# Will this change to a Trainium2 kernel pass its check?

The kernel runs 3 model parts in a row (qformer, siglip, santa) on the 8 cores of one Trainium2 chip. It is written with Tile and Bass and kept as a source tree under src/, which a build step joins into one file. The check builds it, runs it in the instruction-level simulator with the race detector on, and compares the outputs with a reference. The source before the change passes.

## The change

~~~diff
--- a/src/common/order.py
+++ b/src/common/order.py
@@ -53,6 +53,9 @@
         for line, n in marks:
             more = [whole(t) for t in tensors if id(t) not in self.fixed]
             self.done.setdefault((self.lines[line], n), []).extend(more)
+    def tail(self, *engines):
+        for engine in engines:
+            self.mark(engine, self.engines[engine].nop())
     def rest(self, *tensors):
         self.keep([*self.count.items()], *tensors)
     def banks(self, marks, *numbers):
--- a/src/qformer/layer.py
+++ b/src/qformer/layer.py
@@ -30,14 +30,14 @@
         s.keep([marks[2]], plan.q_a, plan.q_b, plan.k_a, plan.k_b)
         s.keep([marks[2]], plan.v, plan.p, plan.pT)
         s.rest(plan.cols_self, *plan.soft.tensors, consts.eye, consts.ones)
+        s.tail("act", "dve")
     wires.push("mix1", lambda rank: [(half_mates(rank), plan.all1[:, rank // 2, :], plan.mix1[:, :])], 4)
 KEYS = range(0, 3), range(3, 11)
 KEYS_BANK = 2
 def source_rows(kit, plan, stream):
     with section(kit, "source_rows") as s:
-        touched = touch(s, 3, plan.w_o[:, 5, 0:384])
         started = close.residual(s, FIRST, plan.b_o, plan.x)
-        pace(s, 4, 5)
+        touch(s, 3, plan.w_o[:, 5, 0:384])
         tiles = (0, 2, "act"), (1, 3, "dve"), (2, 4, "act"), (3, 0, "dve")
         out = [source.turn(s, plan, *tiles[0])]
         gate = s.gate(("pe", s.count["pe"]))
@@ -76,6 +76,7 @@
         s.keep([paired, *projected], plan.all1)
         s.rest(plan.thirds, plan.xn, plan.w_o, plan.w_ck, plan.w_cv, plan.w_2, plan.memT)
         s.rest(plan.cols_a, *plan.stats.tensors, kit.consts.eye, kit.consts.power)
+        s.tail("act", "dve")
     for name in ("keys a", "keys b"):
         wires.swap(name, source.swap(plan, name))
 SCORES = (4, 0, 6)
@@ -123,6 +124,7 @@
         s.banks([mixed[1]], VALUES[1])
         s.keep([marks[2]], plan.cv, *plan.cpT)
         s.rest(plan.cols_a)
+        s.tail("act", "dve")
     wires.push("mix2", lambda rank: [(half_mates(rank), plan.all2[:, rank // 2, :], plan.mix2[:, :])], 4)
 def feed_forward(kit, plan, wires, stream, pack):
     consts, rows, sums, banks, spots = kit.consts, (0, 1), (4, 7), (5, 6), (0, 1)
@@ -163,6 +165,7 @@
         s.rest(pack.cols, plan.cols_c, *plan.stats.tensors, consts.eye, consts.power, consts.eye4, consts.ones, consts.ones4)
         s.keep([summed[1]], plan.hid_rows, plan.b_up)
         s.banks(normed[2:3], 2)
+        s.tail("act", "dve")
     wires.post("parts", [scatter(plan.parts[:, :], plan.part[:, :], "R (S r) n -> S (R r) n")])
 def hand_over(kit, plan, wires, stream, next_plan):
     consts = kit.consts
@@ -193,6 +196,7 @@
         s.banks([done], 0, 5, 6)
         s.rest(plan.rows, plan.wide, plan.y0, plan.g_m, plan.b_m, *plan.stats.tensors[:4])
         s.rest(consts.fold, consts.eye, consts.power)
+        s.tail("dve")
     wires.post("xn0", [gather(plan.all_xn0T[:, :, :], plan.xn0T[:, :], ROWS)])
     with section(kit, "behind_xn0") as s:
         gate = s.gate(delay=LEAVE)
--- a/src/santa/layer.py
+++ b/src/santa/layer.py
@@ -27,6 +27,7 @@
         s.keep([far], plan.own, plan.far)
         s.rest(received, plan.hT, plan.w, plan.b, pack.cols)
         s.rest(kit.consts.ones)
+        s.tail("dve")
     wires.post("qkv", [scatter(plan.received[:, :, :], plan.sent[:, :], "R (S b) n -> S b R n")])
 def attend(kit, plan, wires, stream):
     stream.batch("w_o of santa", kit.lines.opened + 1)
@@ -48,6 +49,7 @@
         s.banks(last[1:], 2)
         s.rest(plan.received, plan.q, plan.k, plan.k_row, plan.kT, plan.v, plan.p, plan.pT)
         s.rest(*plan.soft.tensors, kit.consts.eye)
+        s.tail("dve")
     wires.post("mix", [gather(plan.all_mix[:, :, :], plan.mix[:, :], ROWS)])
 def finish(kit, plan, wires, x):
     with section(kit, "santa_close") as s:
--- a/src/siglip/attention.py
+++ b/src/siglip/attention.py
@@ -65,10 +65,8 @@
     first = chain(s, wide, pairs(1, slice(c.HEAD, c.HEAD + 128)), turned[2:4], start=False)
     mixed = first, chain(s, thin, pairs(1, slice(c.HEAD + 128, 3 * c.HEAD)))
     return turned, exps, mixed
-def send_copies(s, plan, mixed):
-    kit = s.kit
-    copies = lambda tensor: tensor[:, :, :].rearrange("p (c i) n -> p c (i n)", i=2)
-    mix = lambda bank, n: kit.f32(bank)[:n, 0:256].unsqueeze(1).to_broadcast([n, 4, 256])
-    a = add_col(s, "dve", copies(plan.mix_a), mix(2, 128), plan.b_mix[0][:, :], mixed[:1])
-    return a, add_col(s, "act", copies(plan.mix_b), mix(3, c.THIN), plan.b_mix[1][:, :], mixed[1:])
+def finish(s, plan, mixed):
+    flat = lambda tensor: tensor[:, :, :].rearrange("p t n -> p (t n)")
+    a = add_col(s, "dve", flat(plan.mix_a), s.kit.f32(2)[:, 0:256], plan.b_mix[0][:, :], mixed[:1])
+    return a, add_col(s, "act", flat(plan.mix_b), s.kit.f32(3)[: c.THIN, 0:256], plan.b_mix[1][:, :], mixed[1:])
 
--- a/src/siglip/layer.py
+++ b/src/siglip/layer.py
@@ -1,5 +1,6 @@
 from src.common.exchange import gather, scatter
 from src.common.matmul import pace, preload, touch
+from src.common.mesh import half_mates
 from src.common.order import LEAVE, section
 from src.santa import config as after
 from src.santa import project
@@ -15,7 +16,7 @@
         touch(s, 0, plan.w_in[:, 0, 0, :])
         q_out, k_out, v_done, scored, gathered = attention.project(s, plan, received)
         turned, exps, mixed = attention.attend(s, plan, scored, v_done)
-        evacuated = attention.send_copies(s, plan, mixed)
+        evacuated = attention.finish(s, plan, mixed)
         s.keep(evacuated[:1], plan.mix_a)
         s.keep(evacuated[1:], plan.mix_b)
         for n, bank in ((0, 1), (2, 5), (3, 6)):
@@ -28,8 +29,13 @@
         s.rest(plan.xT, plan.w_in, plan.w_qkv, plan.pack.cols, plan.q, plan.k, plan.v, plan.p, plan.pT)
         s.rest(plan.b_heads, *plan.b_mix, *plan.soft.tensors)
         s.rest(kit.consts.eye)
-    thin = scatter(plan.all_b[:, :], plan.mix_b[:, :, :], "R i S n -> S (R i) n")
-    wires.post("mix3", [scatter(plan.all_a[:, :, :], plan.mix_a[:, :, :], "R p S n -> S p R n"), thin])
+        s.tail("act", "dve")
+    def sends(rank):
+        thin = plan.all_b[rank * c.THIN : (rank + 1) * c.THIN, :]
+        for t in range(2):
+            yield half_mates(t), plan.all_a[:, rank, :], plan.mix_a[:, t, :]
+            yield half_mates(t), thin, plan.mix_b[:, t, :]
+    wires.push("mix3", sends, 8)
 def feed_forward(kit, plan, wires, stream, all_y0):
     rows, sums, banks, spots = (5, 6, 7), (3, 4, 2), (0, 6, 1), (7, 5, 0)
     stream.batch("v of santa", kit.lines.opened + 1)
@@ -66,6 +72,7 @@
         s.rest(plan.x1, plan.xn, plan.hmT, plan.hid, plan.hid_rows, plan.b_up, plan.all_a, plan.all_b, plan.w_o, plan.w_thin, plan.w_up)
         s.rest(plan.w_down_a, plan.w_down_b, all_y0, plan.x, plan.b_o, plan.b_down, plan.pack.cols, *plan.stats.tensors)
         s.rest(kit.consts.eye, kit.consts.power, kit.consts.eye4, kit.consts.ones, kit.consts.ones4, kit.consts.zeros)
+        s.tail("act", "dve")
     wires.post("parts3", [scatter(plan.parts[:, :], plan.part[:, :], "R (S r) n -> S (R r) n")])
 def hand_over(kit, plan, wires, stream, next_plan):
     with section(kit, "siglip_fold") as s:
@@ -85,6 +92,7 @@
         s.banks([done], 5)
         s.rest(plan.y1, plan.wide, next_plan.w_kv, *plan.stats.tensors[:4])
         s.rest(kit.consts.fold, kit.consts.eye, kit.consts.power)
+        s.tail("act", "dve")
     wires.post("xn3", [gather(plan.all_xn3T[:, :, :], plan.xn3T[:, :], "R p n -> S p R n")])
     with section(kit, "siglip_widen") as s:
         s.keep([fold.widen(s, plan)], plan.y1_wide, plan.y1)
--- a/src/siglip/plan.py
+++ b/src/siglip/plan.py
@@ -26,7 +26,7 @@
             **lay("act", {"hid_rows": bf(128, c.HIDDEN)}),
             **lay("kv", {"s_xn": bf(128, c.DIM), "hmT": bf(128, c.TILES, c.HALF), "s_hid": bf(128, c.HIDDEN_TILES, c.HALF)}),
             **lay("row", {"x": bf(128, c.ONCE), "x1": bf(128, c.DIM), "wide": bf(16, c.DIM)}),
-            **lay("wire", {"s_mix_a": bf(128, 8, c.HALF), "s_mix_b": bf(c.THIN, 8, c.HALF), "s_all_a": bf(128, 8, c.HALF),
+            **lay("wire", {"s_mix_a": bf(128, 2, c.HALF), "s_mix_b": bf(c.THIN, 2, c.HALF), "s_all_a": bf(128, 8, c.HALF),
                            "s_all_b": bf(128, c.HALF), "s_part": bf(128, c.DIM), "s_parts": bf(128, c.DIM)}, at=22080),
             **lay("wire", {"xn3T": bf(128, 16 * c.TILES), "all_xn3T": bf(128, 8, 16 * c.TILES), "x2_cols": bf(128, 256),
                            "y1_wide": bf(16, 2048), "y1": bf(32, c.DIM)}),
~~~

## Review

The change adds s.tail nops, moves a touch in source_rows of src/qformer/layer.py, and turns siglip's mix3 scatter into a push. What do mark, keep, rest and gate do in src/common/order.py?

~~~text
$ cat -n src/common/order.py | sed -n '1,80p'
1	from contextlib import contextmanager
2	ENGINES = ("pe", "act", "dve", "pool")
3	RING = 8
4	LEAVE = 2400
5	VECTORS = 3
6	class Lines:
7	    def __init__(self, tc):
8	        names = [*ENGINES, *(f"load{k}" for k in range(RING)), *(f"vec{k}" for k in range(VECTORS))]
9	        self.semaphores = {name: tc.alloc_semaphore(name) for name in names}
10	        self.gate, self.opened = tc.alloc_semaphore("gate"), 0
11	def whole(tensor):
12	    return tensor[tuple(slice(None) for _ in tensor.shape)]
13	class Section:
14	    def __init__(self, kit, lines, done):
15	        self.kit, self.lines, self.done = kit, lines, done
16	        self.count, self.reached, self.first, self.fixed = {}, {}, None, {}
17	        self.engines = {"pe": kit.pe, "act": kit.act, "dve": kit.dve, "pool": kit.pool, "sp": kit.sp}
18	    def mark(self, line, ins, by=1):
19	        ins.then_inc(self.lines[line], by)
20	        self.count[line] = self.count.get(line, 0) + by
21	        self.first = self.first or (line, self.count[line])
22	        return line, self.count[line]
23	    def wait(self, engine, *marks):
24	        for mark in marks:
25	            line, n = mark
26	            if self.reached.get((engine, line), 0) < n:
27	                self.engines[engine].wait_ge(self.lines[line], n)
28	                self.reached[engine, line] = n
29	    def op(self, engine, after, call, *args, **kwargs):
30	        self.wait(engine, *after)
31	        return self.mark(engine, call(*args, **kwargs))
32	    def early(self, engine, *tensors, cols=None):
33	        for tensor in tensors:
34	            spot = tensor[(slice(0, 1),) * len(tensor.shape)]
35	            if engine == "act":
36	                zeros, more = self.kit.consts.zeros, {} if cols is None else {"bias": cols[0:1, :]}
37	                func = self.kit.ACT.Copy if cols is None else self.kit.ACT.Identity
38	                mark = self.op("act", (), self.kit.act.activation, spot, zeros[0:1, 0:1], func, **more)
39	                self.keep([mark], zeros)
40	            else:
41	                mark = self.op(engine, (), self.engines[engine].memset, spot, 0.0)
42	        self.wait(engine, mark)
43	    def gate(self, *marks, delay=0):
44	        self.wait("pool", *marks)
45	        lines = self.kit.lines
46	        self.kit.pool.nop(**({"cycle_cnt": delay} if delay else {})).then_inc(lines.gate, 1)
47	        lines.opened += 1
48	        return lines.opened
49	    def keep(self, marks, *tensors):
50	        for t in tensors:
51	            if id(t) in self.kit.fixed:
52	                self.fixed[id(t)] = t
53	        for line, n in marks:
54	            more = [whole(t) for t in tensors if id(t) not in self.fixed]
55	            self.done.setdefault((self.lines[line], n), []).extend(more)
56	    def rest(self, *tensors):
57	        self.keep([*self.count.items()], *tensors)
58	    def banks(self, marks, *numbers):
59	        self.keep(marks, *(self.kit.arena.banks[k] for k in numbers))
60	@contextmanager
61	def section(kit, name):
62	    done = {}
63	    with kit.tc.tile_critical(name=name, done=done):
64	        s = Section(kit, kit.lines.semaphores, done)
65	        yield s
66	        s.rest()
67	        if s.fixed:
68	            line, n = s.first
69	            done.setdefault((s.lines[line], n), []).extend(whole(t) for t in s.fixed.values())
~~~

Section.mark adds a semaphore increment at order.py lines 18 to 22, and rest at line 57 keeps tensors to the counts at that moment; line 66 adds an empty rest at the end of each section. The new siglip code uses wires.push with half_mates and a count of 8, where wires.post stood before, and imports half_mates from src.common.mesh. Which cores does it return for a given argument?

~~~text
$ cat -n src/common/mesh.py | sed -n '1,30p'
1	QUAD = ("core_a", "core_b")
2	EIGHTH = ("core_a", "core_b", "hbm")
3	CORES = 8
4	def half_mates(rank):
5	    return [2 * g + rank % 2 for g in range(4)]
6	SHARDS = {
7	    **{f"qformer_w_{n}": (None, QUAD) for n in ("q", "k", "v", "cq", "ck", "cv", "up")},
8	    **{f"qformer_b_{n}": (QUAD,) for n in ("q", "k", "v", "cq", "ck", "cv", "up")},
9	    "qformer_w_down": (QUAD, None),
10	    "qformer_mem": ("hbm", None),
11	    **{f"siglip_w_{n}": (None, EIGHTH) for n in ("q", "k", "v")},
12	    **{f"siglip_b_{n}": (EIGHTH,) for n in ("q", "k", "v")},
13	    "siglip_w_up": (None, QUAD),
14	    "siglip_b_up": (QUAD,),
15	    "siglip_w_down": (QUAD, None),
16	    **{f"santa_w_{n}": (None, EIGHTH) for n in ("q", "k", "v", "o")},
17	    **{f"santa_b_{n}": (EIGHTH,) for n in ("q", "k", "v", "o")},
18	    "santa_k_past": (EIGHTH, None, None, None),
19	    "santa_v_past": (EIGHTH, None, None, None),
20	}
~~~

mesh.py lines 4 to 5 give the four cores of the argument's parity, so half_mates(t) with t 0 and 1 covers 8 cores. The siglip layer file imports gather and scatter from src.common.exchange. How does that file issue a push or a post?

~~~text
$ cat -n src/common/exchange.py | sed -n '1,80p'
1	from concourse import bass, mybir
2	from concourse.libnrt import PhysicalAddress, get_dma_mask_from_physical, logical_to_physical_core_id
3	from src.common.mesh import CORES
4	GROUP = [list(range(CORES))]
5	NODE = 128
6	DIE, ALL_ENGINES = 4, 0xFFFF
7	class Exchange:
8	    def __init__(self, kit, posts):
9	        self.kit, self.posts = kit, posts
10	        shared = [ap for aps in posts.values() for ap in aps]
11	        self.context = kit.tc.collective(replica_groups=GROUP, shared_outs=shared, sems=len(posts))
12	        self.cc = self.context.__enter__()
13	        self.slots = dict(zip(posts, self.cc.sems, strict=True))
14	    def post(self, name, sends):
15	        total = 0
16	        for kind, dst, src, pattern, sizes in sends:
17	            form = {kind: pattern, "sizes": sizes}
18	            total += self.cc.remote_dma_broadcast_einops(dst, src, remote_sem=self.slots[name], **form)
19	        self.cc.wait_inc(self.slots[name], total, acquire=list(self.posts[name]))
20	    def push(self, name, sends, senders):
21	        slot = self.slots[name]
22	        for arm in self.kit.tc.SwitchCoreId([mybir.EngineType.Pool], n=NODE):
23	            rank, transfers = arm.logical % CORES, []
24	            far = self.route(arm.logical, arm.logical ^ DIE)["dma_engine_mask"]
25	            for mask, other in ((ALL_ENGINES & ~far, 0), (far, DIE)):
26	                pieces = []
27	                for ranks, dst, src in sends(rank):
28	                    there = [self.route(arm.logical, arm.logical - rank + r) for r in ranks if (r ^ rank) & DIE == other]
29	                    to = [bass.Dst(dst, rid=way["routing_id"], pnc=way["pid"], write_sem=slot.sem) for way in there]
30	                    pieces += [([src], [one]) for one in to]
31	                transfers.append(bass.RemoteDMATransfer(dma_engine_mask=mask, pieces=pieces))
32	            self.cc.remote_dma_fused(transfers)
33	        self.cc.wait_inc(slot, senders * bin(far).count("1"), acquire=list(self.posts[name]))
34	    def swap(self, name, sends):
35	        for arm in self.kit.tc.SwitchCoreId([mybir.EngineType.Pool], n=NODE):
36	            route = self.route(arm.logical, arm.logical ^ 1)
37	            for dst, src in sends:
38	                self.cc.remote_dma(dst, src, remote_sem=self.slots[name], **route)
39	            total = len(sends) * engines(route)
40	        self.cc.wait_inc(self.slots[name], total, acquire=list(self.posts[name]))
41	    def to_first(self, name, sends):
42	        slot = self.slots[name]
43	        for arm in self.kit.tc.SwitchCoreId([mybir.EngineType.Pool], n=NODE):
44	            rank = arm.logical % CORES
45	            for dst, src in sends(rank):
46	                self.cc.remote_dma(dst, src, remote_sem=slot, **self.route(arm.logical, arm.logical - rank))
47	            if rank == 0:
48	                total = sum(len(sends(r)) * engines(self.route(r, 0)) for r in range(CORES))
49	                self.cc.wait_inc(slot, total, acquire=list(self.posts[name]))
50	    def store_on_first(self, dst, src):
51	        for arm in self.kit.tc.SwitchCoreId([mybir.EngineType.SP], n=NODE):
52	            if arm.logical % CORES == 0:
53	                self.kit.sp.dma_start(dst, src)
54	    @staticmethod
55	    def route(here, there):
56	        source, target = logical_to_physical_core_id(here), logical_to_physical_core_id(there)
57	        address = PhysicalAddress.from_phys(target)
58	        mask = get_dma_mask_from_physical(source, target)
59	        return {"pid": address.pnc, "routing_id": address.rid, "dma_engine_mask": mask}
60	    def close(self):
61	        self.context.__exit__(None, None, None)
62	def engines(route):
63	    return bin(route["dma_engine_mask"]).count("1")
64	def gather(dst, src, pattern, **sizes):
65	    return "repeat", dst, src, pattern, sizes
66	def scatter(dst, src, pattern, **sizes):
67	    return "rearrange", dst, src, pattern, sizes
~~~

exchange.py line 33 expects senders times the far mask's bit count, while lines 27 to 30 build one piece per pair of source and destination; the new sends yields two such pairs per receiver. Where does lib describe the fused call and its semaphore counting?

~~~text
$ grep -rnE 'def remote_dma_fused|class RemoteDMATransfer|one increment|increments? .*(per|each) |each piece|per piece' lib
(library or docs, not printed)
~~~

The search pointed to tile.py line 1141 for the Tile wrapper of the fused call. What does the wrapper say of the semaphore counting?

~~~text
$ cat -n lib/concourse/tile.py | sed -n '1135,1214p'
(library or docs, not printed)
~~~

tile.py lines 1156 to 1157 say that each write_sem among a transfer's incremented destinations gains one per engine in the mask. Which destinations does incremented hold when two pieces go to one core with one semaphore?

~~~text
$ grep -rnE '\bincremented\b' lib
(library or docs, not printed)
~~~

The incremented property had no text, so the piece rule is still open. What do touch, pace and preload in src/common/matmul.py wait for?

~~~text
$ cat -n src/common/matmul.py | sed -n '1,70p'
1	from concourse import mybir
2	ALU = mybir.AluOpType
3	ACT = mybir.ActivationFunctionType
4	def chain(s, out, pairs, after=(), start=True, stop=True, each=None):
5	    s.wait("pe", *after)
6	    last = len(pairs) - 1
7	    for i, (lhs_t, rhs) in enumerate(pairs):
8	        if each:
9	            s.wait("pe", each[i])
10	        ins = s.kit.pe.matmul(out, lhs_t, rhs, start=start and i == 0, stop=stop and i == last)
11	    return s.mark("pe", ins)
12	def flips(s, moves, after=(), base=0):
13	    s.wait("pe", *after)
14	    for out, in_ in moves:
15	        rows = slice(base, base + in_.shape[0])
16	        ins = s.kit.pe.transpose(out, in_, s.kit.consts.eye[rows, rows])
17	    return s.mark("pe", ins)
18	def columns(s, bank, pieces, out, after=()):
19	    kit = s.kit
20	    s.wait("pe", *after)
21	    for col, first, row in pieces:
22	        spot = kit.f32(bank)[first : first + row.shape[1], col : col + 1]
23	        ins = kit.pe.matmul(spot, row, kit.consts.ones[:, 0:1], start=True, stop=True)
24	    made = s.mark("pe", ins)
25	    parts, n = out.shape
26	    return lambda engine: copy(s, engine, out[:, :], kit.f32(bank)[:parts, :n], [made])
27	def add_col(s, engine, out, in_, col, after=(), scale=None):
28	    if engine == "act":
29	        return s.op("act", after, s.kit.act.activation, out, in_, ACT.Identity, bias=col)
30	    call = s.engines[engine].tensor_scalar
31	    if scale is None:
32	        return s.op(engine, after, call, out, in_, col, None, ALU.add)
33	    return s.op(engine, after, call, out, in_, col, scale, ALU.add, ALU.mult)
34	def preload(s, func, after=()):
35	    consts = s.kit.consts
36	    mark = s.op("act", after, s.kit.act.activation, consts.spill[:, :], consts.zeros[:, 0:1], func)
37	    s.keep([mark], consts.spill)
38	    if s.kit.fixed:
39	        s.keep([mark], consts.zeros)
40	    return mark
41	def warm(s, n, bank):
42	    zeros = s.kit.consts.zeros
43	    for _ in range(n):
44	        ins = s.kit.pe.matmul(s.kit.f32(bank), zeros[:, :128], zeros[:, :], start=True, stop=True)
45	    mark = s.mark("pe", ins)
46	    s.keep([mark], zeros)
47	    return mark
48	def touch(s, bank, weights):
49	    zeros, n = s.kit.consts.zeros, weights.shape[1]
50	    return chain(s, s.kit.f32(bank)[:, :n], [(zeros[:, :128], weights)])
51	PAUSE = 300
52	def pace(s, rounds, bank):
53	    kit, zeros = s.kit, s.kit.consts.zeros
54	    if s.count.get("pe"):
55	        s.wait("pe", ("pe", s.count["pe"]))
56	    kit.pe.nop(cycle_cnt=1)
57	    for k in range(rounds):
58	        ins = kit.pe.matmul(kit.f32(bank), zeros[:, :128], zeros[:, :], start=True, stop=True)
59	        if k < rounds - 1:
60	            kit.pe.nop(cycle_cnt=PAUSE)
61	    paced = s.mark("pe", ins)
62	    s.banks([paced], bank)
63	    s.keep([paced], zeros)
64	    return paced
65	def affine_col(s, engine, out, in_, gain, bias, after=()):
66	    if engine == "act":
67	        return s.op("act", after, s.kit.act.activation, out, in_, ACT.Identity, bias=bias, scale=gain)
68	    return s.op(engine, after, s.engines[engine].tensor_scalar, out, in_, gain, bias, ALU.mult, ALU.add)
69	def copy(s, engine, out, in_, after=(), scale=None):
70	    if scale is not None and engine != "act":
~~~

The change moves the touch of plan.w_o in source_rows behind close.residual and drops touched and pace. What do the lines of src/qformer/layer.py around source_rows use of touched?

~~~text
$ cat -n src/qformer/layer.py | sed -n '12,90p'
12	    with section(kit, "self_attention") as s:
13	        warm(s, 10, 7)
14	        turned = selfattn.turn(s, plan)
15	        biased = scalars.self_attention(s, plan, 6)
16	        for engine in ("act", "dve"):
17	            s.wait(engine, biased)
18	        warm(s, 1, 7)
19	        scores, v_0, v_1 = selfattn.project(s, plan, turned)
20	        columns = scalars.first_close(s, plan, 2)
21	        exps, v_1 = selfattn.soften(s, plan, scores, v_1)
22	        columns = columns()
23	        marks, turned, mixed = selfattn.mix(s, plan, exps, (v_0, v_1))
24	        s.banks([columns], 2)
25	        s.banks(turned, 4, 0, 5, 3, 7)
26	        s.keep(mixed, plan.mix1)
27	        s.banks([mixed[0]], 6)
28	        s.banks([mixed[1]], 1)
29	        s.keep([marks[2]], plan.xs, plan.x, plan.xqT, plan.xsT, plan.w_q, plan.w_k, plan.w_v)
30	        s.keep([marks[2]], plan.q_a, plan.q_b, plan.k_a, plan.k_b)
31	        s.keep([marks[2]], plan.v, plan.p, plan.pT)
32	        s.rest(plan.cols_self, *plan.soft.tensors, consts.eye, consts.ones)
33	    wires.push("mix1", lambda rank: [(half_mates(rank), plan.all1[:, rank // 2, :], plan.mix1[:, :])], 4)
34	KEYS = range(0, 3), range(3, 11)
35	KEYS_BANK = 2
36	def source_rows(kit, plan, stream):
37	    with section(kit, "source_rows") as s:
38	        touched = touch(s, 3, plan.w_o[:, 5, 0:384])
39	        started = close.residual(s, FIRST, plan.b_o, plan.x)
40	        pace(s, 4, 5)
41	        tiles = (0, 2, "act"), (1, 3, "dve"), (2, 4, "act"), (3, 0, "dve")
42	        out = [source.turn(s, plan, *tiles[0])]
43	        gate = s.gate(("pe", s.count["pe"]))
44	        out += [source.turn(s, plan, m, bank, engine) for m, bank, engine in tiles[1:]]
45	        out += [source.turn_rest(s, plan, m, bank, "dve") for m, bank in ((0, 7), (2, 5))]
46	        part = source.keys(s, plan, KEYS_BANK, KEYS[0], out[:4])
47	        for mark, bank in zip((*out, part), (2, 3, 4, 0, 7, 5, KEYS_BANK)):
48	            s.banks([mark], bank)
49	        s.banks([started], *FIRST)
50	        s.keep([started], plan.x, plan.b_o, kit.consts.eye, kit.consts.ones)
51	        s.rest(plan.mem, plan.memT, plan.w_ck, plan.w_o, kit.consts.zeros)
52	    stream.batch("w_cq", gate)
53	THIRD = range(0, 7), range(7, 11)
54	THIRD_BANK = 7
55	def first_close(kit, plan, wires, stream):
56	    stream.batch("w_up", kit.lines.opened + 1)
57	    with section(kit, "first_close") as s:
58	        paired = close.pair(s, plan, plan.all1)
59	        s.gate(paired)
60	        projected = close.project(s, plan, FIRST, plan.all1, plan.w_o, paired)
61	        joined, keys = [source.pair_weights(s, plan, half, w, "act") for half, w in enumerate((plan.w_ck, plan.w_cv))], []
62	        def fill():
63	            keys.append(source.keep_keys(s, plan, KEYS_BANK, source.keys(s, plan, KEYS_BANK, KEYS[1])))
64	            source.third_head(s, plan, THIRD_BANK, THIRD[0], joined)
65	        normed = close.norm(s, plan, FIRST, (0, 3), projected, plan.x1T, plan.cols_a, fill)
66	        third = source.keep_third(s, plan, THIRD_BANK, source.third_head(s, plan, THIRD_BANK, THIRD[1]))
67	        s.keep(keys, plan.ck_a)
68	        s.keep(third[:1], plan.ck_b)
69	        s.keep(third[1:], plan.v_2)
70	        s.banks(keys, KEYS_BANK)
71	        s.banks(third[1:], THIRD_BANK)
72	        s.keep([normed[2], normed[5]], plan.x1T)
73	        s.banks([normed[2]], 0)
74	        s.banks([normed[5]], 3)
75	        s.banks([normed[2], normed[5]], *FIRST)
76	        s.keep([paired, *projected], plan.all1)
77	        s.rest(plan.thirds, plan.xn, plan.w_o, plan.w_ck, plan.w_cv, plan.w_2, plan.memT)
78	        s.rest(plan.cols_a, *plan.stats.tensors, kit.consts.eye, kit.consts.power)
79	    for name in ("keys a", "keys b"):
80	        wires.swap(name, source.swap(plan, name))
81	SCORES = (4, 0, 6)
82	VALUES = (2, 3)
83	ASKED, BACK = 3, 7
84	def cross_start(kit, plan, wires):
85	    with section(kit, "cross_start") as s:
86	        s.early("dve", plan.cq_a, plan.cq_b, plan.soft.nb, plan.soft.rc)
87	        asked = cross.queries(s, plan, ASKED)
88	        back = source.turn_back(s, plan, BACK, ())
89	        source.value(s, plan, 0, VALUES[0])
90	        scored = [cross.scores(s, plan, 0, SCORES[0], asked), cross.scores(s, plan, 1, SCORES[1], ())]
~~~

matmul.py line 50 shows that touch is one PE chain, and source_rows line 38 assigned touched, which lines 39 to 52 do not use. The tail nop adds an increment behind unfinished work. What do the docs say of a nop's increment against earlier instructions of its engine?

~~~text
$ grep -rnE 'nop\(?\)?.*(then_inc|increment|retire|finish|complete|pipeline|in flight)|(then_inc|increment).*\bnop|(complet|retir|finish|increment)[a-z]* (in|out of) (program )?order' docs/trainium-docs
(library or docs, not printed)
~~~

docs/trainium-docs/memories/02-psum.md lines 210 to 214 say a nop's increment can fire while earlier dispatched work of its engine still runs; the piece count stayed unanswered. For the hazard of the tail increments, what do the docs say of a semaphore race and of updates by a sequencer and by an engine on one semaphore?

~~~text
$ grep -rnE '[Ss]emaphore race|race detector.*(semaphore|increment)|different increments|sequencer.*(semaphore|inc )|(wait|value).*reached by (another|other)' docs/trainium-docs
(library or docs, not printed)
~~~

The docs agree that a nop is handled by the sequencer alone (docs 02-vector-engine.md line 333, 02-psum.md line 212). They did not show how the detector names the fault. Which fault does the check report for the tail increments, given that the count per piece in mix3 also stays open?

## Verdict

1. The change adds tail nops on act and dve semaphores, sends mix3 by push, shrinks mix_a and mix_b, and moves a touch.
2. mix3: half_mates(0) and half_mates(1) cover eight cores, and t equals the receiver's parity as in the old scatter. The wait expects 8 times the far mask's bits. Each receiver gets two pieces per transfer; tile.py 1156 counts the incremented destinations, whose rule was not found. Open, likely one increment per transfer.
3. source_rows: touch stays on PE, and lines 39 to 52 do not use touched. Its bank 3 use stays ahead of the turn into bank 3. Likely harmless.
4. Tail: before, each act or dve increment came from an instruction of its engine at completion (order.py 18 to 22). Now a nop increments the same line with no wait. 02-psum.md 212 says it can fire while dispatched work still runs. In self_attention, mixed guards mix1, and the nop follows its engines' last operations. The wait for the last operation's count can be met by the nop's increment while that operation runs. Nothing orders the two increments.
5. This risk weighs most: a semaphore race.

Forecast: semaphore race.

## The check

~~~text
tile_stack_qformer_siglip_santa.py: 41 modules, 2021 lines
E   concourse.bass_interp.WorkerRaceCondition: Worker process crashed during simulation: 1 (exit code 1), 2 (exit code 1), 3 (exit code 1), 4 (exit code 1), 5 (exit code 1), 6 (exit code 1), 7 (exit code 1), 8 (exit code 1)
E   Worker 1 raised bass_rust.SemaphoreRace: Pool (I-6285) waits for semaphore $102 act >= 10, which can be met by Activation (I-296) (incremented it to 1), Activation (I-415) (incremented it to 2), Activation (I-417) (incremented it to 3), Activation (I-469) (incremented it to 4), Activation (I-471) (incremented it to 5), Activation (I-473) (incremented it to 6), Activation (I-475) (incremented it to 7), Activation (I-477) (incremented it to 8), Activation (I-504) (incremented it to 9), Activation (I-519) (incremented it to 10) and also by Activation (I-296) (incremented it to 1), Activation (I-415) (incremented it to 2), Activation (I-417) (incremented it to 3), Activation (I-469) (incremented it to 4), Activation (I-471) (incremented it to 5), Activation (I-473) (incremented it to 6), Activation (I-475) (incremented it to 7), Activation (I-477) (incremented it to 8), Activation (I-504) (incremented it to 9), Activation (I-520) (incremented it to 11): on hardware the wait may pass after either.
E   (The other workers' errors are in this exception's `raised`, and on stderr.)
1 failed
~~~

## Finding the cause

The check answered with SemaphoreRace: Pool I-6285 waits for act at 10, which I-519 or I-520 can meet. The piece count is not shown by it. What does check.log say of I-520 and I-6285, with source lines?

~~~text
$ grep -rnE 'I-520|I-6285|order\.py|src/.*\.py:[0-9]+|SemaphoreRace' check.log
29:bass_rust.SemaphoreRace: Pool (I-6294) waits for semaphore $102 act >= 10, which can be met by Activation (I-296) (incremented it to 1), Activation (I-415) (incremented it to 2), Activation (I-417) (incremented it to 3), Activation (I-469) (incremented it to 4), Activation (I-471) (incremented it to 5), Activation (
43:bass_rust.SemaphoreRace: Pool (I-6285) waits for semaphore $102 act >= 10, which can be met by Activation (I-296) (incremented it to 1), Activation (I-415) (incremented it to 2), Activation (I-417) (incremented it to 3), Activation (I-469) (incremented it to 4), Activation (I-471) (incremented it to 5), Activation (
57:bass_rust.SemaphoreRace: Pool (I-6279) waits for semaphore $102 act >= 10, which can be met by Activation (I-296) (incremented it to 1), Activation (I-415) (incremented it to 2), Activation (I-417) (incremented it to 3), Activation (I-469) (incremented it to 4), Activation (I-471) (incremented it to 5), Activation (
71:bass_rust.SemaphoreRace: Pool (I-6291) waits for semaphore $102 act >= 10, which can be met by Activation (I-296) (incremented it to 1), Activation (I-415) (incremented it to 2), Activation (I-417) (incremented it to 3), Activation (I-469) (incremented it to 4), Activation (I-471) (incremented it to 5), Activation (
85:bass_rust.SemaphoreRace: Pool (I-6276) waits for semaphore $102 act >= 10, which can be met by Activation (I-296) (incremented it to 1), Activation (I-415) (incremented it to 2), Activation (I-417) (incremented it to 3), Activation (I-469) (incremented it to 4), Activation (I-471) (incremented it to 5), Activation (
99:bass_rust.SemaphoreRace: Pool (I-6288) waits for semaphore $102 act >= 10, which can be met by Activation (I-296) (incremented it to 1), Activation (I-415) (incremented it to 2), Activation (I-417) (incremented it to 3), Activation (I-469) (incremented it to 4), Activation (I-471) (incremented it to 5), Activation (
113:bass_rust.SemaphoreRace: Pool (I-6282) waits for semaphore $102 act >= 10, which can be met by Activation (I-296) (incremented it to 1), Activation (I-415) (incremented it to 2), Activation (I-417) (incremented it to 3), Activation (I-469) (incremented it to 4), Activation (I-471) (incremented it to 5), Activation 
127:bass_rust.SemaphoreRace: Pool (I-6273) waits for semaphore $102 act >= 10, which can be met by Activation (I-296) (incremented it to 1), Activation (I-415) (incremented it to 2), Activation (I-417) (incremented it to 3), Activation (I-469) (incremented it to 4), Activation (I-471) (incremented it to 5), Activation 
142:E   Worker 1 raised bass_rust.SemaphoreRace: Pool (I-6285) waits for semaphore $102 act >= 10, which can be met by Activation (I-296) (incremented it to 1), Activation (I-415) (incremented it to 2), Activation (I-417) (incremented it to 3), Activation (I-469) (incremented it to 4), Activation (I-471) (incremented i
~~~

The fault comes from tail in order.py. Which lines of src/ call tail, and which other lines use a nop with an increment?

~~~text
$ grep -rnE '\.tail\(|\.nop\(|def tail' src
src/common/order.py:46:        self.kit.pool.nop(**({"cycle_cnt": delay} if delay else {})).then_inc(lines.gate, 1)
src/common/order.py:56:    def tail(self, *engines):
src/common/order.py:58:            self.mark(engine, self.engines[engine].nop())
src/common/matmul.py:56:    kit.pe.nop(cycle_cnt=1)
src/common/matmul.py:60:            kit.pe.nop(cycle_cnt=PAUSE)
src/qformer/layer.py:33:        s.tail("act", "dve")
src/qformer/layer.py:79:        s.tail("act", "dve")
src/qformer/layer.py:127:        s.tail("act", "dve")
src/qformer/layer.py:168:        s.tail("act", "dve")
src/qformer/layer.py:199:        s.tail("dve")
src/santa/layer.py:30:        s.tail("dve")
src/santa/layer.py:52:        s.tail("dve")
src/siglip/layer.py:32:        s.tail("act", "dve")
src/siglip/layer.py:75:        s.tail("act", "dve")
src/siglip/layer.py:95:        s.tail("act", "dve")
~~~

The log showed the same wait for act at 10 raised on eight workers, without source lines, and the grep showed the ten tail calls and the nop at order.py line 58. Does an own-count wait ahead of each nop cure the race, and does the push then pass?

The message names Pool instructions waiting for act at 10. Activation I-519 makes the count 10, but I-520 can make it too with I-519 missing. I-520 is likely the nop that tail issues at order.py line 58 for self_attention (qformer/layer.py line 33), directly behind the last act operation. The nop is handled by the sequencer, so its increment can come while I-519 still runs in the engine. The semaphore then shows 10 from nine finished operations plus the nop. The wait for 10 is likely the one that guards mix1 for the push at line 34, so it may pass before the last operation has finished. The added tail method and its calls set this off, because tail places no wait for the engine's own count ahead of the nop.

~~~diff
--- a/src/common/order.py
+++ b/src/common/order.py
@@ -55,6 +55,7 @@
             self.done.setdefault((self.lines[line], n), []).extend(more)
     def tail(self, *engines):
         for engine in engines:
+            self.wait(engine, (engine, self.count.get(engine, 0)))
             self.mark(engine, self.engines[engine].nop())
     def rest(self, *tensors):
         self.keep([*self.count.items()], *tensors)
~~~

With the wait, each tail nop increments after the engine's last counted operation has finished, so the count 10 of act has one maker. The SemaphoreRace should go for all ten tail calls. The kernel likely passes; the piece count of mix3 is the remaining doubt.

~~~text
tile_stack_qformer_siglip_santa.py: 41 modules, 2022 lines
Relative error of output 0 in the simulator: 4.840e-03
Relative error of output 1 in the simulator: 6.041e-03
Relative error of output 2 in the simulator: 6.837e-03
1 passed
~~~

## Why

The change fails through Section.tail in src/common/order.py, which let a nop on act or dve increment the engine's semaphore with no wait for the operation ahead of it. The check raised SemaphoreRace: a Pool wait for act at 10 could be met by Activation I-519, or by I-520 with I-519 missing. That I-520 is the nop of self_attention, and that the wait guards mix1, is likely; the printed log lines name no source lines. The kernel passed once tail waited for the engine's own count before each nop, with the push of mix3 and the new siglip layout in place. That patch covered all ten tail calls together, so the runs do not isolate one call. In these runs, a nop's increment behind an unfinished operation on the same semaphore failed, and one behind a wait for that operation's count held.

Read before the verdict: src/common/order.py:1-80, src/common/mesh.py:1-30, src/common/exchange.py:1-80, lib/concourse/tile.py:1135-1214, src/common/matmul.py:1-70, src/qformer/layer.py:12-90.
